# Will this change to a Trainium2 kernel pass its check?

The kernel runs 3 model parts in a row (ditl, mixerb, mamba370) on the 8 cores of one Trainium2 chip. It is written with Tile and Bass and kept as a source tree under src/, which a build step joins into one file. The check builds it, runs it in the instruction-level simulator with the race detector on, and compares the outputs with a reference. The source before the change passes.

## The change

~~~diff
--- a/src/common/memory_map.py
+++ b/src/common/memory_map.py
@@ -54,7 +54,7 @@
 _put("w_v", [128, 8, 128], BF16, "boot", "qkv")
 _put("w_o", [128, 8, 1024], BF16, "boot", "proj")
 _put("w_up", [128, 8, 512], BF16, "boot", "ffn")
-_put("w_dn", [128, 4, 1024], BF16, "boot", "ffn")
+_put("w_dn", [128, 4, 1024], BF16, "boot", "sum0")
 for _i in range(2):
     _put(f"g_t{_i}", [128, 768], BF16, "boot", "sum1")
     _put(f"tu{_i}", [128, 2, 384], BF16, "boot", "sum1")
@@ -80,17 +80,17 @@
 _put("xoT", [128, 8, 64], F32, "norm1", "proj")
 for _h in "ba":
     _put("mixT_" + _h, [128, 8, 32], BF16, "attn", "proj")
-    _put("x1_" + _h, [128, 8, 32], F32, "proj", "sum0")
+    _put("x1_" + _h, [128, 8, 32], F32, "proj", "sum1")
     _put("x1h_" + _h, [128, 8, 32], BF16, "proj", "proj")
     _put("h2_" + _h, [128, 8, 32], BF16, "proj", "ffn")
-    _put("y0_" + _h, [128, 8, 32], BF16, "fin", "sum0")
+    _put("y0_" + _h, [128, 8, 32], BF16, "fin", "min")
 _put("diag", [128, 18, 128], BF16, "boot", "mixing")
 _put("ub", [128, 4, 260], BF16, "boot", "min")
 for _h in "ba":
-    _put("hid_" + _h, [128, 4, 256], BF16, "ffn", "ffn", at=_x - 8192 if _h == "b" else None)
-    _put("part_" + _h, [128, 8, 8, 32], BF16, "ffn", "fin")
+    _put("hid_" + _h, [128, 4, 256], BF16, "ffn", "sum0", at=_x - 8192 if _h == "b" else None)
+    _put("part_" + _h, [128, 8, 8, 32], BF16, "ffn", "tok1")
 _put("y0_rows_b", [128, 2, 1024], BF16, "fin", "tok1", at=BUFFERS["hT"][0])
-_put("y0_rows_a", [128, 2, 1024], BF16, "fin", "sum1")
+_put("y0_rows_a", [128, 2, 1024], BF16, "fin", "end")
 _put("ht", [128, 2, 768], BF16, "tok0", "tok1", at=BUFFERS["w_mod_a"][0])
 _put("u", [128, 3, 768], BF16, "tok0", "tok1")
 _put("x1m", [128, 2, 768], BF16, "tok0", "sum1")
--- a/src/common/mlp.py
+++ b/src/common/mlp.py
@@ -18,10 +18,10 @@
         last = max(m for m in range(len(made)) if banks[m] // 2 == pair)
         sec.free(made[last], prog.banks.pair(pair))
     return made
-def down_parts(prog, sec, w, hid, part, made, groups, whole=None, free=(), hidden=None):
+def down_parts(prog, sec, w, hid, part, made, groups, whole=None, free=()):
     nc, pe, act, dve = prog.nc, prog.pe, prog.act, prog.dve
     last = hid.shape[1] - 1
-    for m in hidden or range(last + 1):
+    for m in range(last + 1):
         pe.after(made[m] if made else None)
         for i, (bank, tiles) in enumerate(groups):
             if m == 0 and i < len(free):
@@ -31,7 +31,6 @@
                 inst = nc.tensor.matmul(out[:, k * N : (k + 1) * N], w[:, m, ft * 128 : (ft + 1) * 128], hid[:, m, :],
                                         start=m == 0 and k == 0, stop=m == last, skip_group_check=True)
             if m < last:
-                sec.hold(pe, prog.banks.pair(bank // 2))
                 continue
             ready = pe.up(inst)
             src = out[:, 0 : len(tiles) * N].rearrange("p (f r t) -> p f r t", f=len(tiles), r=8)
@@ -40,7 +39,5 @@
             lane.after(ready)
             lane.up(nc.vector.tensor_copy(dst, src) if lane is dve else nc.scalar.copy(dst, src))
             sec.hold(lane, prog.banks.pair(bank // 2), whole or part)
-    if hidden and hidden[-1] < last:
-        pe.up(inst)
     sec.hold(pe, w, hid)
 
--- a/src/ditl/ffn.py
+++ b/src/ditl/ffn.py
@@ -14,13 +14,11 @@
             tables.load(prog, "exp")
         sec.hold(prog.act, hid, sb("col_a"))
         sec.hold(prog.pe, h2)
-def down(prog, half, name="", hidden=None):
+def down(prog, half):
     nc, sb, pool = prog.nc, prog.sb, prog.pool
     hid, x1 = sb("hid_" + half), sb("x1_" + half)
-    with prog.section(f"ffn_down_{half}{name}") as sec:
-        down_parts(prog, sec, sb("w_dn"), hid, sb("part_" + half), None, DOWN, hidden=hidden)
-        if hidden and hidden[-1] < 3:
-            return
+    with prog.section("ffn_down_" + half) as sec:
+        down_parts(prog, sec, sb("w_dn"), hid, sb("part_" + half), None, DOWN)
         m = pool.up(nc.gpsimd.tensor_tensor(x1[:], x1[:], along(sb("gated")[:, 1, :], OWN), ALU.add))
         sec.free(m, x1, sb("gated"))
 
--- a/src/ditl/norm1.py
+++ b/src/ditl/norm1.py
@@ -3,7 +3,7 @@
 from src.common.norms import inverse_root, stats_from
 from src.ditl.config import EPS, FT, MEAN, RSTD, VAR
 ALU, ACTF = mybir.AluOpType, mybir.ActivationFunctionType
-WARM_BANK = 4
+WARM_BANK, WARM = 4, {0: 4, 2: 2}
 BANKS = range(4)
 def normalize(prog):
     nc, sb, pe, act, dve = prog.nc, prog.sb, prog.pe, prog.act, prog.dve
@@ -33,14 +33,14 @@
         rooted[3] = root(3, m)
         for j in (2, 1, 3):
             normed[j] = apply(j, rooted[j])
-        warm.keep(prog, sec, WARM_BANK, 3)
+        warm.keep(prog, sec, WARM_BANK, 6)
         for j in (0, 2, 1, 3):
             pe.after(normed[j])
             for ft in range(FT):
                 c = (ft % 2) * 512 + j * 128
                 inst = nc.tensor.transpose(prog.banks.b16(ft // 2)[:, c : c + 128], xh[:, j, ft * 128 : (ft + 1) * 128], sb("ident")[:])
-            if j == 0:
-                warm.keep(prog, sec, WARM_BANK, 4)
+            if j in WARM:
+                warm.keep(prog, sec, WARM_BANK, WARM[j])
         sec.hold(dve, st)
         sec.hold(act, st, sb("eps"))
         sec.free(pe.up(inst), xh, sb("ident"), prog.banks.pair(0), prog.banks.pair(1))
--- a/src/mamba370/layer.py
+++ b/src/mamba370/layer.py
@@ -5,30 +5,28 @@
     sb = prog.sb
     act, dve = prog.act, prog.dve
     with prog.section("mamba") as sec:
-        warm.keep(prog, sec, GATE_BANK, 16)
+        warm.keep(prog, sec, GATE_BANK, 13)
         m_rst, m_tok = norm.roots(prog, sec)
         m_dt = proj.dt(prog, sec)
         u = {GET: proj.u_tile(prog, GET), PUT: proj.u_tile(prog, PUT)}
         softplus = decay.exponent(prog, sec, m_dt, m_tok)
         tables.load(prog, "silu")
         ub = {GET: proj.scale_u(prog, GET, u[GET], m_rst), PUT: proj.scale_u(prog, PUT, u[PUT])}
-        silu = {}
-        for tile, other in ((GET, VAL), (PUT, VAL + 1)):
-            u[other] = proj.u_tile(prog, other)
-            silu[tile] = conv.silu(prog, tile, conv.convolve(prog, tile, (ub[tile], m_rst)))
         gates = proj.gates(prog)
+        silu = {tile: conv.silu(prog, tile, conv.convolve(prog, tile, (ub[tile], m_rst))) for tile in (GET, PUT)}
+        gu = proj.scale_gates(prog, gates)
+        m_sg = conv.silu_gates(prog, gu)
+        u |= {tile: proj.u_tile(prog, tile) for tile in (VAL, VAL + 1)}
         m_dt, m_parts = decay.dt(prog, softplus)
         ub |= {tile: proj.scale_u(prog, tile, u[tile]) for tile in (VAL, VAL + 1)}
         for tile in (VAL, VAL + 1):
             silu[tile] = conv.silu(prog, tile, conv.convolve(prog, tile, (ub[tile],)))
         m_neg = decay.runs(prog, sec, m_parts, ub[VAL + 1])
-        gu = proj.scale_gates(prog, gates)
         dt_read = softplus
         spread = [decay.spread(prog, sec, 0, dt_read), decay.spread(prog, sec, 1, ub[GET])]
         linked = mixing.link(prog, sec, silu[GET], silu[PUT], m_neg)
         m_vdt = mixing.values(prog, sec, m_dt, silu[VAL], silu[VAL + 1])
         mixing.skips(prog)
-        m_sg = conv.silu_gates(prog, gu)
         tables.load(prog, "exp")
         fades = [decay.fade(prog, h, spread[h], m_neg) for h in (0, 1)]
         for h in (2, 3):
--- a/src/mamba370/out.py
+++ b/src/mamba370/out.py
@@ -24,7 +24,7 @@
     n = FT * OWN
     bank = prog.banks.f32(SUM_BANK)
     with prog.section("mamba_sum") as sec:
-        warm.keep(prog, sec, WARM_BANK, 16)
+        warm.keep(prog, sec, WARM_BANK, 8)
         m = add_up(prog, bank[:, 0 : n + OWN], every[:].rearrange("p s f t -> p s (f t)"))
         sec.free(m, every, sb("ident"))
         m = inverse_root(prog, rst[:], bank[:, n : n + OWN], EPS, m)
--- a/src/mixerb/rows.py
+++ b/src/mixerb/rows.py
@@ -9,8 +9,7 @@
     nc, sb, pe, act, dve = prog.nc, prog.sb, prog.pe, prog.act, prog.dve
     st, h, xn, gain = sb("row_stats"), sb("ht"), sb("xn"), sb(f"g_t{block}")
     tables.load(prog, "gelu")
-    if block:
-        warm.keep(prog, sec, WARM_ROWS, 14)
+    warm.keep(prog, sec, WARM_ROWS, 8)
     x = [prog.banks.b16(b)[:, 0:D] for b in ROW_BANKS]
     turned = [pe.up(turn_tile(prog, prog.banks.b16(ROW_BANKS[j]), [every], j)) for j in range(2)]
     counted = columns(prog, sec)
--- a/src/mixerb/sums.py
+++ b/src/mixerb/sums.py
@@ -13,7 +13,8 @@
             for j in range(2):
                 nc.tensor.matmul(bank[:, ft * OWN : (ft + 1) * OWN], x1[:, j, ft * 128 : (ft + 1) * 128], sb("pick")[:, j, :],
                                  start=ft == j == 0, stop=False, skip_group_check=True)
-        warm.keep(prog, sec, WARM_BANK, 13 if block == 0 else 15)
+        if block:
+            warm.keep(prog, sec, WARM_BANK, 12)
         m = add_up(prog, bank, parts[:].rearrange("p s f t -> p s (f t)"), begun=True)
         sec.free(m, x1, parts, sb("pick"), sb("ident"))
         dve.after(m)
--- a/src/schedule.py
+++ b/src/schedule.py
@@ -62,43 +62,43 @@
     ffn.down(prog, "b")
     exchange.scatter("part_b", sb("part_b"))
     ffn.up(prog, "a")
-    ffn.down(prog, "a", "0", (0, 1))
     finish.finish(prog, "b")
     exchange.gather("y0_b", sb("y0_b")[:, 0:6, :])
     enter.stats(prog, 0, sb("y0_b"))
     exchange.gather_rows("stat0", sb("stat_row"))
     token_mix.sums_of_up(prog, 0)
-    ffn.down(prog, "a", "1", (2, 3))
     exchange.let_pass("y0_all_b")
     exchange.gather("y0_rest", sb("y0_b")[:, 6:8, :])
-    exchange.scatter("part_a", sb("part_a"))
 def mixer(prog):
     sb, exchange = prog.sb, prog.exchange
     load_later(prog)
     block.run(prog, 0, sb("y0_all_b"))
     exchange.scatter("partm0", sb("partm0"))
-    finish.finish(prog, "a")
-    output.store(prog, "b")
+    ffn.down(prog, "a")
     token_mix.sums_of_up(prog, 1)
     sums.add(prog, 0, sb("x2_own"))
     exchange.gather("x2", sb("x2_own"))
     enter.stats(prog, 1, sb("x2_own"))
     exchange.gather_rows("stat1", sb("stat_row"))
     exchange.let_pass("x2_all")
-    exchange.gather("y0_a", sb("y0_a"))
+    exchange.scatter("part_a", sb("part_a"))
+    output.store(prog, "b")
     mamba_setup.diagonals(prog)
     block.run(prog, 1, sb("x2_all"))
     exchange.scatter("partm1", sb("partm1"))
-    output.store(prog, "a")
+    finish.finish(prog, "a")
     sums.add(prog, 1, sb("y1"))
     exchange.gather("y1", sb("y1"))
     mamba_norm.stats(prog)
     exchange.gather_rows("rms", sb("rms_row"))
+    exchange.let_pass("y1_all")
+    exchange.gather("y0_a", sb("y0_a"))
     mamba_norm.fold_gain(prog)
 def mamba(prog):
     mamba_layer.run(prog)
     prog.exchange.scatter("partu", prog.sb("partu"))
     mixerb_output.store(prog)
+    output.store(prog, "a")
     mamba_out.finish(prog)
     prog.exchange.gather("y2", prog.sb("y2"))
     mamba_output.store(prog)
~~~

## Review

The diff edits phase lifetimes in src/common/memory_map.py, such as w_dn to sum0 and part_a to tok1, so placement decides whether tiles collide. What do the file's _put calls, fixed offsets and cursor rules say about the tiles around the edited lines?

~~~text
$ cat -n src/common/memory_map.py | sed -n '1,80p'
1	from concourse import mybir
2	from src.common.phases import PHASE
3	F32, BF16 = mybir.dt.float32, mybir.dt.bfloat16
4	SLAB = 212_000
5	BUFFERS = {}
6	_at = {"next": 0}
7	def _put(name, shape, dtype, born, dies, at=None):
8	    size = 4 if dtype == F32 else 2
9	    for d in shape[1:]:
10	        size *= d
11	    off = _at["next"] if at is None else at
12	    BUFFERS[name] = (off, shape, dtype, PHASE[born], PHASE[dies])
13	    _at["next"] = off + size + -size % 32
14	    return _at["next"]
15	_put("ident", [128, 128], BF16, "boot", "end", at=0)
16	_put("zeros", [128, 512], BF16, "boot", "end")
17	_put("steps", [128, 384], BF16, "boot", "end")
18	_put("mask3", [128, 384], BF16, "boot", "end")
19	_put("ones", [128, 128], BF16, "boot", "end")
20	_put("pick32", [128, 2, 32], F32, "boot", "boot")
21	_put("pick", [128, 2, 32], BF16, "boot", "end")
22	_put("b_v", [1, 128], BF16, "boot", "qkv")
23	_put("rows", [1, 1536], BF16, "boot", "sum1")
24	_put("w1", [1, 2, 384], BF16, "attn", "sum1")
25	_put("one", [1, 1], F32, "boot", "end")
26	_put("one_row", [1, 128], F32, "boot", "end")
27	_put("stat_row", [1, 2, 32], F32, "fin", "sum0")
28	_put("rms_row", [1, 1, 32], F32, "sum1", "sum1")
29	_put("ones_row", [1, 512], BF16, "boot", "end")
30	_put("vec_a", [22, 128], BF16, "boot", "attn")
31	_put("vec_m", [48, 128], BF16, "boot", "mod")
32	_put("vec_b", [78, 128], BF16, "boot", "attn")
33	_put("col_a", [128, 22], F32, "boot", "end")
34	_put("col_m", [128, 48], F32, "boot", "qkv")
35	_put("col_b", [128, 78], F32, "boot", "end")
36	_put("eps", [128, 2], F32, "boot", "end")
37	_put("heads", [128, 12], BF16, "boot", "end")
38	_put("skip", [128, 4], F32, "boot", "end")
39	_put("cond_in", [1, 128], BF16, "boot", "mod")
40	_put("cond", [128, 1], BF16, "mod", "mod")
41	_put("mod_mine_a", [128, 16], F32, "mod", "mod")
42	_put("mod_mine_b", [128, 32], F32, "mod", "mod")
43	_put("mod", [128, 48], F32, "norm1", "end")
44	_put("stat1", [128, 4, 16], F32, "norm1", "norm1")
45	_put("gated", [128, 2, 8], F32, "norm1", "end")
46	_put("cen", [128, 8, 32], F32, "proj", "end")
47	_put("sq", [128, 8, 32], BF16, "proj", "end")
48	_put("root", [128, 32], F32, "proj", "end")
49	_put("stat2", [128, 64], F32, "attn", "attn")
50	_put("w_mod_a", [128, 2048], BF16, "boot", "mod", at=16_384)
51	_put("w_mod_b", [128, 4096], BF16, "boot", "mod")
52	_put("w_q", [128, 8, 128], BF16, "boot", "qkv")
53	_put("w_k", [128, 8, 128], BF16, "boot", "qkv")
54	_put("w_v", [128, 8, 128], BF16, "boot", "qkv")
55	_put("w_o", [128, 8, 1024], BF16, "boot", "proj")
56	_put("w_up", [128, 8, 512], BF16, "boot", "ffn")
57	_put("w_dn", [128, 4, 1024], BF16, "boot", "ffn")
58	for _i in range(2):
59	    _put(f"g_t{_i}", [128, 768], BF16, "boot", "sum1")
60	    _put(f"tu{_i}", [128, 2, 384], BF16, "boot", "sum1")
61	    _put(f"td{_i}", [128, 3, 256], BF16, "boot", "sum1")
62	    _put(f"cu{_i}", [128, 6, 384], BF16, "boot", "sum1")
63	    _put(f"cd{_i}", [128, 3, 768], BF16, "boot", "sum1")
64	_put("w_in", [128, 8, 772], BF16, "boot", "min")
65	_put("w_om", [128, 2, 1024], BF16, "boot", "mout")
66	for _i in range(4):
67	    _x = _put(f"x{_i}", [128, 1024], BF16, "boot", "norm1", at=111_744 if _i == 0 else None)
68	_put("xh", [128, 4, 1024], BF16, "norm1", "norm1")
69	_put("hT", [128, 8, 512], BF16, "norm1", "qkv")
70	_put("qT", [128, 512], BF16, "qkv", "attn")
71	_put("kT", [128, 512], BF16, "qkv", "attn")
72	_put("val", [128, 4, 128], BF16, "qkv", "attn")
73	for _i in range(4):
74	    _put(f"prob{_i}", [128, 512], BF16, "attn", "attn")
75	for _i in range(4):
76	    _put(f"probT{_i}", [128, 4, 128], BF16, "attn", "attn")
77	for _i in range(2):
78	    _put(f"mix{_i}", [128, 128], BF16, "attn", "attn")
79	_put("xo", [64, 1024], BF16, "boot", "norm1")
80	_put("xoT", [128, 8, 64], F32, "norm1", "proj")
~~~

The lines show w_mod_a at 16384 (4096 bytes) and w_mod_b, w_q, w_k, w_v, w_o, w_up and w_dn following in cursor order, with x0 at 111744. The later tiles, hid and part included, lie below line 80. Which tiles share w_dn, hid_a, part_a and y0_rows_a bytes?

~~~text
$ cat -n src/common/memory_map.py | sed -n '80,150p'
80	_put("xoT", [128, 8, 64], F32, "norm1", "proj")
81	for _h in "ba":
82	    _put("mixT_" + _h, [128, 8, 32], BF16, "attn", "proj")
83	    _put("x1_" + _h, [128, 8, 32], F32, "proj", "sum0")
84	    _put("x1h_" + _h, [128, 8, 32], BF16, "proj", "proj")
85	    _put("h2_" + _h, [128, 8, 32], BF16, "proj", "ffn")
86	    _put("y0_" + _h, [128, 8, 32], BF16, "fin", "sum0")
87	_put("diag", [128, 18, 128], BF16, "boot", "mixing")
88	_put("ub", [128, 4, 260], BF16, "boot", "min")
89	for _h in "ba":
90	    _put("hid_" + _h, [128, 4, 256], BF16, "ffn", "ffn", at=_x - 8192 if _h == "b" else None)
91	    _put("part_" + _h, [128, 8, 8, 32], BF16, "ffn", "fin")
92	_put("y0_rows_b", [128, 2, 1024], BF16, "fin", "tok1", at=BUFFERS["hT"][0])
93	_put("y0_rows_a", [128, 2, 1024], BF16, "fin", "sum1")
94	_put("ht", [128, 2, 768], BF16, "tok0", "tok1", at=BUFFERS["w_mod_a"][0])
95	_put("u", [128, 3, 768], BF16, "tok0", "tok1")
96	_put("x1m", [128, 2, 768], BF16, "tok0", "sum1")
97	_put("xc", [128, 2, 768], BF16, "chan0", "chan1")
98	_put("hidm", [128, 3, 256], BF16, "chan0", "chan1")
99	_put("hc", [128, 6, 256], BF16, "chan0", "chan1", at=BUFFERS["prob0"][0])
100	_put("xn", [128, 768], BF16, "tok0", "tok1")
101	for _i in range(2):
102	    _put(f"partm{_i}", [128, 8, 6, 32], BF16, f"chan{_i}", f"sum{_i}")
103	_put("x2_own", [128, 6, 32], BF16, "sum0", "sum0")
104	_put("y1", [128, 6, 32], BF16, "sum1", "end")
105	_put("y1_rows", [128, 2, 768], BF16, "min", "end", at=BUFFERS["prob0"][0])
106	_put("row_stats", [128, 6], F32, "tok0", "tok1", at=BUFFERS["stat2"][0])
107	_put("stat3", [128, 2, 20], F32, "tok0", "chan1", at=BUFFERS["stat1"][0])
108	_put("uc", [128, 4, 256], BF16, "min", "mixing", at=BUFFERS["w_o"][0])
109	_put("rst", [128, 256], F32, "min", "min")
110	_put("tok", [128, 2], F32, "min", "min")
111	_put("gu", [128, 2, 256], F32, "min", "min")
112	_put("sg", [128, 2, 256], BF16, "min", "mixing")
113	for _n in ("dt_pre", "dt_low", "dt", "a", "neg_run"):
114	    _put(_n, [128, 2, 4], F32, "min", "mixing")
115	_put("a_parts", [128, 2, 2, 4], BF16, "min", "mixing")
116	_put("rate", [128, 4], F32, "min", "mixing")
117	_put("fade", [128, 4, 384], BF16, "min", "mixing")
118	_put("link", [128, 384], BF16, "min", "mixing")
119	_put("lf", [128, 4, 384], BF16, "mixing", "mixing")
120	_put("vdt", [128, 2, 256], BF16, "mixing", "mixing")
121	for _n in ("m2", "m2g", "sqm"):
122	    _put(_n, [128, 2, 256], BF16, "mixing", "mout")
123	_put("partu", [128, 8, 9, 32], BF16, "mout", "msum")
124	_put("rst2", [128, 32], F32, "msum", "msum")
125	_put("tmp2", [128, 8, 32], F32, "msum", "msum")
126	_put("y2", [128, 8, 32], BF16, "msum", "end")
127	for _n in ("00", "01", "10", "11"):
128	    _put("y2_rows" + _n, [128, 512], BF16, "end", "end", at=BUFFERS["w_o"][0] if _n == "00" else None)
129	_put("mod_all_a", [128, 8, 16], F32, "boot", "end", at=166_400)
130	_put("mod_all_b", [128, 8, 32], F32, "boot", "end")
131	for _h in "ba":
132	    _put("mix_all_" + _h, [128, 8, 32], BF16, "boot", "end")
133	    _put("h2_all_" + _h, [128, 8, 8, 32], BF16, "boot", "end")
134	    _put("part_all_" + _h, [128, 8, 8, 32], BF16, "boot", "end")
135	_put("y0_all_a", [128, 8, 8, 32], BF16, "boot", "end")
136	_put("y0_all_b", [128, 8, 6, 32], BF16, "boot", "end")
137	_put("y0_rest_b", [128, 8, 2, 32], BF16, "boot", "end")
138	_put("stat_all", [1, 2, 8, 32], F32, "boot", "end")
139	_put("rms_all", [1, 1, 8, 32], F32, "boot", "end")
140	_put("partm_all", [128, 8, 6, 32], BF16, "boot", "end")
141	_put("x2_all", [128, 8, 6, 32], BF16, "boot", "end")
142	_put("y1_all", [128, 8, 6, 32], BF16, "boot", "end")
143	_put("partu_all", [128, 8, 9, 32], BF16, "boot", "end")
~~~

Placed by sizes, hid_a is 117888 to 119936, part_a 119936 to 124032, y0_rows_a 132224 to 136320, and w_dn 59392 to 67584. Of the other printed tiles only x3, xh and hT share those bytes. Which src lines use BUFFERS or PHASE?

~~~text
$ grep -rnE 'BUFFERS|PHASE\b|phase|def (hold|free|section|keep|let_pass|scatter|gather|gather_rows|land|up|after)\b|^(from|import) .*(arena|exchange|section)' src
src/ditl/ffn.py:8:def up(prog, half):
src/common/warm.py:5:def keep(prog, sec, bank, n):
src/common/arena.py:2:from src.common.memory_map import BUFFERS, SLAB
src/common/arena.py:10:    spans = [(off, off + _bytes(shape, dtype), born, dies, name) for name, (off, shape, dtype, born, dies) in BUFFERS.items()]
src/common/arena.py:24:            for name, (off, shape, dtype, _, _) in BUFFERS.items()
src/common/lanes.py:7:    def up(self, inst):
src/common/lanes.py:11:    def after(self, *marks):
src/common/lanes.py:24:    def free(self, mark, *tensors):
src/common/lanes.py:26:    def hold(self, lane, *tensors):
src/common/memory_map.py:2:from src.common.phases import PHASE
src/common/memory_map.py:5:BUFFERS = {}
src/common/memory_map.py:12:    BUFFERS[name] = (off, shape, dtype, PHASE[born], PHASE[dies])
src/common/memory_map.py:92:_put("y0_rows_b", [128, 2, 1024], BF16, "fin", "tok1", at=BUFFERS["hT"][0])
src/common/memory_map.py:94:_put("ht", [128, 2, 768], BF16, "tok0", "tok1", at=BUFFERS["w_mod_a"][0])
src/common/memory_map.py:99:_put("hc", [128, 6, 256], BF16, "chan0", "chan1", at=BUFFERS["prob0"][0])
src/common/memory_map.py:105:_put("y1_rows", [128, 2, 768], BF16, "min", "end", at=BUFFERS["prob0"][0])
src/common/memory_map.py:106:_put("row_stats", [128, 6], F32, "tok0", "tok1", at=BUFFERS["stat2"][0])
src/common/memory_map.py:107:_put("stat3", [128, 2, 20], F32, "tok0", "chan1", at=BUFFERS["stat1"][0])
src/common/memory_map.py:108:_put("uc", [128, 4, 256], BF16, "min", "mixing", at=BUFFERS["w_o"][0])
src/common/memory_map.py:128:    _put("y2_rows" + _n, [128, 512], BF16, "end", "end", at=BUFFERS["w_o"][0] if _n == "00" else None)
src/common/phases.py:6:PHASE = {name: i for i, name in enumerate(ORDER)}
src/common/exchange.py:15:    def gather(self, name, mine):
src/common/exchange.py:18:    def scatter(self, name, mine):
src/common/exchange.py:21:    def gather_rows(self, name, mine):
src/common/exchange.py:23:    def let_pass(self, buffer):
src/common/program.py:2:from src.common.arena import Arena
src/common/program.py:5:from src.common.exchange import Exchange
src/common/program.py:20:    def section(self, name):
~~~

The diff moves scatter, gather, finish, down and store calls in src/schedule.py and adds a let_pass on y1_all. What does the unchanged schedule hold up to the start of mixer()?

~~~text
$ cat -n src/schedule.py | sed -n '1,80p'
1	from src.common import consts
2	from src.common.program import Program
3	from src.common.loading import vector_rows
4	from src.ditl import loads as ditl_loads
5	from src.ditl import attention, ffn, finish, mod, norm1, output, own, proj, qkv
6	from src.mamba370 import layer as mamba_layer
7	from src.mamba370 import loads as mamba_loads
8	from src.mamba370 import norm as mamba_norm
9	from src.mamba370 import out as mamba_out
10	from src.mamba370 import output as mamba_output
11	from src.mamba370 import setup as mamba_setup
12	from src.mixerb import block, enter, sums, token_mix
13	from src.mixerb import loads as mixerb_loads
14	from src.mixerb import output as mixerb_output
15	def run(tc, ins, outs):
16	    prog = Program(tc, ins, outs)
17	    with tc.manual_schedule(), prog.exchange.open() as handle:
18	        prog.exchange.attach(handle)
19	        prog.stream.run("loads_vectors", ditl_loads.vectors(prog), "act")
20	        prog.stream.run("loads_first", ditl_loads.first(prog))
21	        consts.first(prog)
22	        mod.first(prog)
23	        prog.exchange.gather("mod_a", prog.sb("mod_mine_a"))
24	        load_own(prog)
25	        load_ditl(prog)
26	        ditl(prog)
27	        mixer(prog)
28	        mamba(prog)
29	def load_ditl(prog):
30	    vec = prog.sb("vec_b")
31	    vectors = vector_rows(vec, mixerb_loads.vectors(prog.ins)) + mamba_loads.vectors(prog, vec)
32	    prog.stream.run("loads_ditl", ditl_loads.rest(prog) + mixerb_loads.rows(prog) + [(vec, vectors)])
33	def load_own(prog):
34	    vec = prog.sb("vec_b")
35	    prog.read_rank("pool")
36	    loads = ditl_loads.sliced(prog, consts.dram(prog.nc)) + [(vec, mamba_loads.own_taps(prog, vec))]
37	    prog.stream.run("loads_own", loads, "pool")
38	def load_later(prog):
39	    prog.read_rank("sp")
40	    loads = mixerb_loads.block(prog, 1) + mamba_loads.all_of(prog) + mamba_loads.own_values(prog)
41	    prog.stream.run("loads_later", loads, after=prog.sb("y0_all_b"))
42	def ditl(prog):
43	    sb, exchange = prog.sb, prog.exchange
44	    consts.columns(prog, "m", 7)
45	    consts.columns(prog, "a", 7)
46	    mod.add_ones(prog)
47	    norm1.normalize(prog)
48	    qkv.project(prog)
49	    attention.attend(prog)
50	    exchange.gather("mod_b", sb("mod_mine_b"))
51	    for half in "ba":
52	        exchange.scatter("mix_" + half, sb("mixT_" + half))
53	    mod.add_rest(prog)
54	    own.biases(prog)
55	    consts.later(prog)
56	    for half in "ba":
57	        proj.project(prog, half)
58	        exchange.gather("h2_" + half, sb("h2_" + half))
59	    consts.columns(prog, "b", 7)
60	    prog.stream.run("loads_block0", mixerb_loads.block(prog, 0), after=sb("h2_all_b"))
61	    ffn.up(prog, "b")
62	    ffn.down(prog, "b")
63	    exchange.scatter("part_b", sb("part_b"))
64	    ffn.up(prog, "a")
65	    ffn.down(prog, "a", "0", (0, 1))
66	    finish.finish(prog, "b")
67	    exchange.gather("y0_b", sb("y0_b")[:, 0:6, :])
68	    enter.stats(prog, 0, sb("y0_b"))
69	    exchange.gather_rows("stat0", sb("stat_row"))
70	    token_mix.sums_of_up(prog, 0)
71	    ffn.down(prog, "a", "1", (2, 3))
72	    exchange.let_pass("y0_all_b")
73	    exchange.gather("y0_rest", sb("y0_b")[:, 6:8, :])
74	    exchange.scatter("part_a", sb("part_a"))
75	def mixer(prog):
76	    sb, exchange = prog.sb, prog.exchange
77	    load_later(prog)
78	    block.run(prog, 0, sb("y0_all_b"))
79	    exchange.scatter("partm0", sb("partm0"))
80	    finish.finish(prog, "a")
~~~

The grep named src/common/arena.py line 10, which builds spans from BUFFERS, and the diff sends part_a and y0_a at new places in the exchange order. How does src/common/exchange.py, where gather and let_pass are defined, order and queue transfers?

~~~text
$ cat -n src/common/exchange.py | sed -n '1,60p'
1	from src.common.names import BUFFER
2	class Exchange:
3	    def __init__(self, prog):
4	        self.prog = prog
5	        self.slot = {name: i for i, name in enumerate(BUFFER)}
6	    def open(self):
7	        outs = [self.prog.sb(name)[:] for name in dict.fromkeys(BUFFER.values())]
8	        return self.prog.tc.collective(replica_groups=[list(range(8))], sems=len(BUFFER), shared_outs=outs)
9	    def attach(self, handle):
10	        self.handle = handle
11	    def _send(self, name, mine, **pattern):
12	        sem, every = self.handle.sems[self.slot[name]], self.prog.sb(BUFFER[name])
13	        inc = self.handle.remote_dma_broadcast_einops(every[:], mine[:], remote_sem=sem, **pattern)
14	        self.handle.wait_inc(sem, inc, acquire=[every[:]])
15	    def gather(self, name, mine):
16	        dims = " ".join("abcd"[: len(mine.shape) - 1])
17	        self._send(name, mine, repeat=f"R p {dims} -> S p R {dims}")
18	    def scatter(self, name, mine):
19	        dims = " ".join("abcd"[: len(mine.shape) - 2])
20	        self._send(name, mine, rearrange=f"R p S {dims} -> S p R {dims}")
21	    def gather_rows(self, name, mine):
22	        self._send(name, mine, repeat="R p w t -> S p w R t")
23	    def let_pass(self, buffer):
24	        nc = self.prog.nc
25	        nc.gpsimd.keepalive_nop([nc.gpsimd.lower_ap(self.prog.sb(buffer)[:])])
~~~

The exchange lines show one semaphore slot per name with sends, and let_pass as a nop on gpsimd. Open hazards: PSUM banks for down of half a, WARM_ROWS in block 0, reordered mamba u and gate banks, and output.store in mamba. Which bank numbers do src lines give?

~~~text
$ grep -rnE '^(DOWN|UP|BANKS|[A-Z_0-9, ]*(BANK|BANKS|WARM|PAIR|SUM|ROWS|GET|VAL)[A-Z_0-9, ]*) *=|WARM_ROWS|GATE_BANK' src
src/ditl/norm1.py:6:WARM_BANK = 4
src/ditl/norm1.py:7:BANKS = range(4)
src/ditl/proj.py:8:BANKS, WARM_BANK = (0, 1), 5
src/ditl/mix.py:3:O_BANKS, T_BANK = (4, 5), 6
src/ditl/output.py:2:BANKS = (6, 7)
src/ditl/norm2.py:4:BANKS = (2, 3)
src/ditl/mod.py:4:BANK, COND_BANK = 6, 4
src/ditl/own.py:6:BANK = 6
src/ditl/finish.py:7:BANK = 0
src/ditl/attention.py:4:S_BANKS, PT_BANKS = (0, 1, 2), (3, 7)
src/ditl/ffn.py:7:UP_BANKS, DOWN = (0, 1, 2, 3), ((4, (0, 1)), (5, (2, 3)), (6, (4, 5)), (7, (6, 7)))
src/ditl/qkv.py:6:Q_BANK, K_BANK, V_BANK = 4, 7, 6
src/ditl/qkv.py:7:WARM_BANK = 5
src/mixerb/config.py:10:ROW_BANKS, STAT_BANK, X1_PAIRS, TURN_BANKS = (6, 7), 5, (3, 0), (2, 3)
src/mixerb/config.py:11:W1_BANK = 2
src/mixerb/config.py:12:ENTER_BANKS = (0, 3)
src/mixerb/config.py:13:WARM_ROWS = 0
src/mixerb/config.py:14:WARM_BANK = 4
src/mixerb/config.py:15:UP_BANKS, SUM_BANK = (4, 5, 6), 2
src/mixerb/config.py:16:DOWN = ((7, (0, 1)), (0, (2, 3)), (1, (4,)), (4, (5,)))
src/mixerb/rows.py:4:from src.mixerb.config import FT, ROW_BANKS, STAT_BANK, WARM_ROWS
src/mixerb/rows.py:13:        warm.keep(prog, sec, WARM_ROWS, 14)
src/mixerb/rows.py:17:    warm.keep(prog, sec, WARM_ROWS, 2)
src/mamba370/proj.py:3:from src.mamba370.config import DT_BANK, GATE_BANK, HEADS, KT, T, U_BANKS, W_DT, W_GATE, W_U
src/mamba370/proj.py:23:    out = prog.banks.f32(GATE_BANK)
src/mamba370/proj.py:34:    src = prog.banks.f32(GATE_BANK)[:, 0 : 2 * T].rearrange("p (i t) -> p i t", i=2)
src/mamba370/norm.py:5:SPREAD_BANK, TOK_BANK = 0, 1
src/mamba370/config.py:8:GET, PUT, VAL = 0, 1, 2
src/mamba370/config.py:10:G_A, TAP_PG, TAP_VAL, G_O = 48, 56, 64, 72
src/mamba370/config.py:12:ENTER_BANK, DT_BANK = 0, 2
src/mamba370/config.py:13:U_BANKS = (3, 4, 5, 6)
src/mamba370/config.py:14:GATE_BANK = 7
src/mamba370/config.py:15:CONV_BANKS = (0, 1, 4, 5)
src/mamba370/config.py:16:RUN_BANK, DECAY_BANKS, LINK_BANK, TURN_BANK, MIX_BANKS = 6, (2, 3), 6, 4, (0, 1)
src/mamba370/config.py:17:OUT, SS_BANK, SUM_BANK = ((2, (0, 1)), (3, (2, 3)), (5, (4, 5)), (7, (6, 7))), 6, 2
src/mamba370/config.py:18:WARM_BANK = 4
src/mamba370/output.py:2:BANKS = ((0, 3), (5, 7))
src/mamba370/layer.py:3:from src.mamba370.config import GATE_BANK, GET, G_O, HEADS, PUT, VAL
src/mamba370/layer.py:8:        warm.keep(prog, sec, GATE_BANK, 16)
src/mamba370/layer.py:39:        warm.keep(prog, sec, GATE_BANK, 4)
~~~

The grep gave ffn DOWN banks 4 to 7, finish bank 0, WARM_ROWS bank 0, ditl output banks 6 and 7, U_BANKS 3 to 6 and CONV_BANKS 0, 1, 4, 5. For the moved scale_gates and u_tile, and for scale_u, which engine reads which bank or rst, and behind which marks, in src/mamba370/proj.py?

~~~text
$ cat -n src/mamba370/proj.py | sed -n '1,60p'
1	from concourse import mybir
2	from src.common.elementwise import across
3	from src.mamba370.config import DT_BANK, GATE_BANK, HEADS, KT, T, U_BANKS, W_DT, W_GATE, W_U
4	ALU = mybir.AluOpType
5	def dt(prog, sec):
6	    nc, sb, pe = prog.nc, prog.sb, prog.pe
7	    y, w, out = sb("y1_all"), sb("w_in"), prog.banks.f32(DT_BANK)
8	    for j in range(2):
9	        for q in range(4):
10	            for ft in range(KT):
11	                inst = nc.tensor.matmul(out[32 * q : 32 * q + 32, j * HEADS : (j + 1) * HEADS], y[:, 4 * j + q, ft, :], w[:, ft, W_DT : W_DT + HEADS],
12	                                        start=ft == 0, stop=ft == KT - 1)
13	    sec.hold(pe, y, w)
14	    return pe.up(inst)
15	def channels(prog, out, first):
16	    nc, pe, y, w = prog.nc, prog.pe, prog.sb("y1_all"), prog.sb("w_in")
17	    for ft in range(KT):
18	        inst = nc.tensor.matmul(out, w[:, ft, first : first + 128], y[:, :, ft, :], start=ft == 0, stop=ft == KT - 1)
19	    return pe.up(inst)
20	def u_tile(prog, tile):
21	    return channels(prog, prog.banks.f32(U_BANKS[tile])[:, 0:T], W_U[tile])
22	def gates(prog):
23	    out = prog.banks.f32(GATE_BANK)
24	    for i in range(2):
25	        m = channels(prog, out[:, i * T : (i + 1) * T], W_GATE + 128 * i)
26	    return m
27	def scale_u(prog, tile, *ready):
28	    nc, sb, dve = prog.nc, prog.sb, prog.dve
29	    dve.after(*ready)
30	    return dve.up(nc.vector.tensor_tensor(sb("ub")[:, tile, 3 : 3 + T], prog.banks.f32(U_BANKS[tile])[:, 0:T], sb("rst")[:], ALU.mult))
31	def scale_gates(prog, *ready):
32	    nc, sb, dve = prog.nc, prog.sb, prog.dve
33	    dve.after(*ready)
34	    src = prog.banks.f32(GATE_BANK)[:, 0 : 2 * T].rearrange("p (i t) -> p i t", i=2)
35	    return dve.up(nc.vector.tensor_tensor(sb("gu")[:], src, across(sb("rst")[:], 2), ALU.mult))
~~~

The lines show scale_u and scale_gates on vector, waiting for passed marks, with rst read unmarked by scale_gates. silu_gates now comes before the silu of VAL, so its mark m_sg no longer stands behind later scalar work. In src/mamba370/mixing.py, which readers wait on which marks?

~~~text
$ cat -n src/mamba370/mixing.py | sed -n '1,80p'
1	from concourse import mybir
2	from src.common.elementwise import along
3	from src.mamba370.config import GET, HEADS, LINK_BANK, MIX_BANKS, PUT, T, TURN_BANK, VAL
4	ALU, ACTF = mybir.AluOpType, mybir.ActivationFunctionType
5	def link(prog, sec, *ready):
6	    nc, sb, pe, dve = prog.nc, prog.sb, prog.pe, prog.dve
7	    uc, out = sb("uc"), prog.banks.f32(LINK_BANK)
8	    pe.after(*ready)
9	    nc.tensor.matmul(out[:, 0:T], uc[:, PUT, 0:128], uc[:, GET, :], start=True, stop=True)
10	    m = pe.up(nc.tensor.matmul(out[:, T : T + 128], uc[:, PUT, 128:256], uc[:, GET, 128:256], start=True, stop=True))
11	    dve.after(m)
12	    return dve.up(nc.vector.tensor_copy(sb("link")[:], out[:, 0:384]))
13	def values(prog, sec, m_dt, *ready):
14	    nc, sb, pe, dve = prog.nc, prog.sb, prog.pe, prog.dve
15	    uc, bank = sb("uc"), prog.banks.b16(TURN_BANK)
16	    pe.after(*ready)
17	    for j in range(2):
18	        for i in range(2):
19	            inst = nc.tensor.transpose(bank[:, j * 256 + i * 128 : j * 256 + (i + 1) * 128], uc[:, VAL + i, j * 128 : (j + 1) * 128], sb("ident")[:])
20	    m = pe.up(inst)
21	    dve.after(m, m_dt)
22	    for j in range(2):
23	        src = bank[:, j * 256 : (j + 1) * 256].rearrange("p (h e) -> p h e", h=HEADS)
24	        dst = sb("vdt")[:, j, :].rearrange("p (h e) -> p h e", h=HEADS)
25	        m = dve.up(nc.vector.tensor_tensor(dst, src, along(sb("dt")[:, j, :], 64), ALU.mult))
26	    return m
27	def weights(prog, head, *ready):
28	    nc, sb, dve = prog.nc, prog.sb, prog.dve
29	    dve.after(*ready)
30	    return dve.up(nc.vector.tensor_tensor(sb("lf")[:, head, :], sb("fade")[:, head, :], sb("link")[:], ALU.mult))
31	def skips(prog):
32	    nc, sb = prog.nc, prog.sb
33	    for i in range(2):
34	        nc.tensor.matmul(prog.banks.f32(MIX_BANKS[i])[:, 0:T], sb("diag")[:, 16 + i, :], sb("uc")[:, VAL + i, :], start=True, stop=True)
35	def heads(prog, i, *ready):
36	    nc, sb, pe = prog.nc, prog.sb, prog.pe
37	    out, vdt, lf = prog.banks.f32(MIX_BANKS[i]), sb("vdt"), sb("lf")
38	    pe.after(*ready)
39	    for h in (2 * i, 2 * i + 1):
40	        rows = slice(64 * (h % 2), 64 * (h % 2) + 64)
41	        nc.tensor.matmul(out[rows, 0:T], vdt[:, 0, h * 64 : (h + 1) * 64], lf[:, h, 0:T], start=False, stop=False, skip_group_check=True)
42	        inst = nc.tensor.matmul(out[rows, 128:T], vdt[:, 1, h * 64 : (h + 1) * 64], lf[:, h, T:384], start=False, stop=True, skip_group_check=True)
43	    return pe.up(inst)
44	def gate(prog, i, g_o, *ready):
45	    nc, sb, act, dve = prog.nc, prog.sb, prog.act, prog.dve
46	    m2 = sb("m2")
47	    dve.after(*ready)
48	    m = dve.up(nc.vector.tensor_tensor(m2[:, i, :], prog.banks.f32(MIX_BANKS[i])[:, 0:T], sb("sg")[:, i, :], ALU.mult))
49	    act.after(m)
50	    squared = act.up(nc.scalar.activation(sb("sqm")[:, i, :], m2[:, i, :], ACTF.Square))
51	    dve.after(m)
52	    return dve.up(nc.vector.tensor_scalar(sb("m2g")[:, i, :], m2[:, i, :], g_o, None, ALU.mult)), squared
~~~

The mixing lines show link, values and heads waiting for passed marks, and skips unmarked after link; the marks passed to gate were not shown. ENTER_BANKS holds bank 0 and finish uses it, while the warm.keep now also opens block 0 there. Where does src free PSUM pairs, and on which lane does it hold them?

~~~text
$ grep -rnE 'banks\.pair\(|ENTER_BANKS\[|nc.tensor.matmul\(prog.banks.f32\(bank|m_sg|def keep' src
src/ditl/norm1.py:46:        sec.free(pe.up(inst), xh, sb("ident"), prog.banks.pair(0), prog.banks.pair(1))
src/ditl/proj.py:33:        sec.free(ready, prog.banks.pair(0))
src/ditl/mod.py:17:        sec.free(m, prog.banks.pair(COND_BANK // 2))
src/ditl/mod.py:26:    sec.free(m, mine, prog.banks.pair(BANK // 2))
src/ditl/finish.py:18:        sec.free(m, prog.banks.pair(BANK // 2))
src/ditl/attention.py:41:        sec.hold(dve, banks.pair(1), banks.pair(3), banks.pair(2))
src/ditl/qkv.py:26:        sec.free(made[3], banks.pair(0))
src/ditl/qkv.py:27:        sec.free(made[1], banks.pair(0))
src/ditl/qkv.py:28:        sec.free(made[7], banks.pair(1))
src/ditl/qkv.py:29:        sec.free(made[5], banks.pair(1))
src/ditl/qkv.py:43:        sec.free(m, sb("kT"), sb("mod"), col, banks.pair(K_BANK // 2))
src/ditl/qkv.py:46:        sec.free(m, sb("qT"), sb("mod"), col, banks.pair(Q_BANK // 2))
src/ditl/qkv.py:56:    sec.free(m, hT, sb("w_v"), sb("b_v"), sb("ones_row"), prog.banks.pair(V_BANK // 2))
src/mixerb/sums.py:21:        sec.free(m, out, prog.banks.pair(SUM_BANK // 2), sb("col_b"))
src/mixerb/token_mix.py:59:        sec.free(m, w1, prog.banks.pair(W1_BANK // 2))
src/common/warm.py:5:def keep(prog, sec, bank, n):
src/common/warm.py:7:    sec.free(prog.pe.up(inst), prog.sb("zeros"), prog.sb("ident"), prog.banks.pair(bank // 2))
src/common/mlp.py:19:        sec.free(made[last], prog.banks.pair(pair))
src/common/mlp.py:34:                sec.hold(pe, prog.banks.pair(bank // 2))
src/common/mlp.py:42:            sec.hold(lane, prog.banks.pair(bank // 2), whole or part)
src/common/consts.py:40:    n, pair = vec.shape[0], prog.banks.pair(bank // 2)
src/common/store.py:15:        sec.free(m, rows, prog.banks.pair(banks[j] // 2))
src/common/store.py:26:    sec.free(m, rows, prog.banks.pair(bank // 2))
src/common/own_norm.py:58:        sec.hold(lane, *{b // 2: prog.banks.pair(b // 2) for b in banks}.values())
src/mamba370/layer.py:31:        m_sg = conv.silu_gates(prog, gu)
src/mamba370/layer.py:43:            g, s = mixing.gate(prog, i, sb("col_b")[:, G_O + i : G_O + i + 1], m, m_sg)
src/mamba370/out.py:36:        sec.hold(dve, y2, y1, rst, tmp, prog.banks.pair(SUM_BANK // 2))
~~~

The grep lists pair frees with marks: warm.py line 7 on pe, finish.py line 18, store.py lines 15 and 26; mlp.py line 42 is a hold on the copying lane; layer.py line 43 gives gate its m_sg. What do free and hold in src/common/lanes.py do?

~~~text
$ cat -n src/common/lanes.py | sed -n '1,60p'
1	from concourse import mybir
2	ENGINES = ("pe", "act", "dve", "pool")
3	class Lane:
4	    def __init__(self, tc, name, engine):
5	        self.name, self.eng, self.n = name, engine, 0
6	        self.sem = tc.alloc_semaphore("lane_" + name)
7	    def up(self, inst):
8	        inst.then_inc(self.sem, 1)
9	        self.n += 1
10	        return (self, self.n)
11	    def after(self, *marks):
12	        for m in marks:
13	            if m is not None:
14	                self.eng.wait_ge(m[0].sem, m[1])
15	class Section:
16	    def __init__(self, prog, name):
17	        self.prog, self.name, self.done, self.held = prog, name, {}, []
18	    def __enter__(self):
19	        for lane in self.prog.lanes:
20	            lane.n = 0
21	        self.guard = self.prog.tc.tile_critical(name=self.name, done=self.done)
22	        self.guard.__enter__()
23	        return self
24	    def free(self, mark, *tensors):
25	        self.done.setdefault((mark[0].sem, mark[1]), []).extend(t[:] for t in tensors)
26	    def hold(self, lane, *tensors):
27	        self.held.append((lane, tensors))
28	    def loaded(self, sem, count, *tensors):
29	        self.done.setdefault((sem, count), []).extend(t[:] for t in tensors)
30	    def __exit__(self, kind, value, trace):
31	        if kind is None:
32	            for lane, tensors in [h for h in self.held if h[0].n]:
33	                self.free((lane, lane.n), *tensors)
34	            for lane in self.prog.lanes:
35	                if lane.n:
36	                    self.done.setdefault((lane.sem, lane.n), [])
37	        return self.guard.__exit__(kind, value, trace)
38	def make_lanes(tc):
39	    nc = tc.nc
40	    return [Lane(tc, n, e) for n, e in zip(ENGINES, (nc.tensor, nc.scalar, nc.vector, nc.gpsimd))]
~~~

Free and hold put completion marks on the tile_critical guard. Separately, y2 is gathered but memory_map lines 129 to 143 hold no y2_all, so a shared landing buffer is possible, and output.store of half a now follows the partu send. Which buffer does the BUFFER table in src/common/names.py give each name?

~~~text
$ grep -rnE . src/common/names.py
1:BUFFER = {
2:    "mod_a": "mod_all_a", "mod_b": "mod_all_b",
3:    "mix_b": "mix_all_b", "mix_a": "mix_all_a",
4:    "h2_b": "h2_all_b", "h2_a": "h2_all_a",
5:    "part_b": "part_all_b", "part_a": "part_all_a",
6:    "y0_b": "y0_all_b", "y0_rest": "y0_rest_b", "y0_a": "y0_all_a",
7:    "stat0": "stat_all", "partm0": "partm_all", "x2": "x2_all",
8:    "stat1": "stat_all", "partm1": "partm_all", "y1": "y1_all",
9:    "rms": "rms_all", "partu": "partu_all", "y2": "h2_all_a",
10:}
~~~

The table lands y2 in h2_all_a, and part_a, y0_a each have their own buffer, so no printed later send rewrites y0_all_a. output.store of half a now uses banks 6 and 7 after the partu send and mixerb_output.store; SS_BANK is 6 and OUT includes 7, while warm.keep frees pair 3 early. Who reads those banks in src/mamba370/out.py?

~~~text
$ cat -n src/mamba370/out.py | sed -n '1,45p'
1	from concourse import mybir
2	from src.common import warm
3	from src.common.elementwise import across
4	from src.common.mlp import down_parts
5	from src.common.norms import inverse_root
6	from src.common.partials import add_up
7	from src.mamba370.config import EPS, FT, OUT, OWN, SS_BANK, SUM_BANK, T, WARM_BANK
8	ALU = mybir.AluOpType
9	CHANNELS = 2048
10	def parts(prog, sec, gated, squares):
11	    nc, sb, pe, act = prog.nc, prog.sb, prog.pe, prog.act
12	    part, ss = sb("partu"), prog.banks.f32(SS_BANK)[:, 0:T]
13	    down_parts(prog, sec, sb("w_om"), sb("m2g"), part[:, :, 0:FT, :], gated, OUT, part)
14	    pe.after(squares[-1])
15	    for i in range(2):
16	        inst = nc.tensor.matmul(ss, sb("ones")[:], sb("sqm")[:, i, :], start=i == 0, stop=i == 1)
17	    act.after(pe.up(inst))
18	    act.up(nc.scalar.mul(part[:, :, FT, :], ss.rearrange("p (r t) -> p r t", r=8), 1.0 / CHANNELS))
19	    sec.hold(pe, sb("ones"))
20	    sec.hold(act, part)
21	def finish(prog):
22	    nc, sb, dve = prog.nc, prog.sb, prog.dve
23	    every, y1, y2, rst, tmp = sb("partu_all"), sb("y1"), sb("y2"), sb("rst2"), sb("tmp2")
24	    n = FT * OWN
25	    bank = prog.banks.f32(SUM_BANK)
26	    with prog.section("mamba_sum") as sec:
27	        warm.keep(prog, sec, WARM_BANK, 16)
28	        m = add_up(prog, bank[:, 0 : n + OWN], every[:].rearrange("p s f t -> p s (f t)"))
29	        sec.free(m, every, sb("ident"))
30	        m = inverse_root(prog, rst[:], bank[:, n : n + OWN], EPS, m)
31	        dve.after(m)
32	        m = dve.up(nc.vector.tensor_tensor(tmp[:], bank[:, 0:n].rearrange("p (f t) -> p f t", f=FT), across(rst[:], FT), ALU.mult))
33	        dve.after(m)
34	        dve.up(nc.vector.tensor_tensor(y2[:, 0:6, :], tmp[:, 0:6, :], y1[:], ALU.add))
35	        dve.up(nc.vector.tensor_tensor(y2[:, 6:8, :], tmp[:, 6:8, :], y1[:, 0:2, :], ALU.add))
36	        sec.hold(dve, y2, y1, rst, tmp, prog.banks.pair(SUM_BANK // 2))
37	        sec.hold(prog.act, sb("eps"), rst)
~~~

The last lines show scalar reading SS_BANK 6 and down_parts handling OUT banks through line 42 of src/common/mlp.py; which lane copies bank 7 was not shown, so that point stays open. Unread code includes the warm.keep in block 0 of rows.py, conv.py and the tile_critical guard.

## Verdict

1. The change delays half a: down to after block 0, finish to after block 1, the y0_a gather to the end of mixer(), before fold_gain, and its store to mamba(). It also changes warm.keep calls and moves the mamba gates.
2. Memory: hid_a is at 117888 to 119936, part_a at 119936 to 124032, y0_rows_a at 132224 to 136320, w_dn at 59392 to 67584. The printed map places there only x3, xh and hT, which die by qkv. Closed.
3. Landing buffers: names.py gives part_a and y0_a their own buffers; y2 lands in h2_all_a, not y0_all_a. Closed.
4. Pool order: let_pass on x2_all and y1_all follows, in program order, the x2 and stat1 sends and the y1 and rms sends respectively, so no printed line makes a peer wait on a later send. Likely no cycle.
5. Mamba: scale_gates follows scale_u of GET on vector, which waited for m_rst. The u tiles of VAL and VAL + 1 use banks 5 and 6; conv of VAL and VAL+1 uses banks 4 and 5, behind ub marks. link, values and gate take their own marks. conv.py stayed unread.
6. PSUM across sections: marks go to tile_critical through free and hold; down_parts holds its pairs on the copying lane.
7. Open: bank 0 in rows.py for block 0, already warmed at line 17, and pair 3 after partu, where scalar reads bank 6. This weighs most; it is likely covered by the section guard.

Forecast: passes.

## The check

~~~text
tile_stack_ditl_mixerb_mamba370.py: 56 modules, 1777 lines
Relative error of output 0 in the simulator: 2.312e-03
Relative error of output 1 in the simulator: 5.175e-03
Relative error of output 2 in the simulator: 6.724e-03
1 passed
~~~

## What the pass rests on

The check passed, so the open PSUM points did not fail it. The moved scale_gates in src/mamba370/layer.py now stands in program order right after the convolutions and silu of GET and PUT, and its gates mark may be what orders its read of bank 7. Does src/mamba370/conv.py add any vector wait between scale_u of PUT and scale_gates?

~~~text
$ grep -rnE . src/mamba370/conv.py
1:from concourse import mybir
2:from src.mamba370.config import CONV_BANKS, T
3:ACTF = mybir.ActivationFunctionType
4:def convolve(prog, tile, ready):
5:    nc, sb, pe = prog.nc, prog.sb, prog.pe
6:    out = prog.banks.f32(CONV_BANKS[tile])[:, 0:T]
7:    pe.after(*ready)
8:    for tap in range(4):
9:        inst = nc.tensor.matmul(out, sb("diag")[:, 4 * tile + tap, :], sb("ub")[:, tile, tap : tap + T], start=tap == 0, stop=tap == 3)
10:    return pe.up(inst)
11:def silu(prog, tile, ready):
12:    nc, sb, act = prog.nc, prog.sb, prog.act
13:    act.after(ready)
14:    return act.up(nc.scalar.activation(sb("uc")[:, tile, :], prog.banks.f32(CONV_BANKS[tile])[:, 0:T], ACTF.Silu))
15:def silu_gates(prog, ready):
16:    nc, sb, act = prog.nc, prog.sb, prog.act
17:    act.after(ready)
18:    return act.up(nc.scalar.activation(sb("sg")[:].rearrange("p i t -> p (i t)"), sb("gu")[:].rearrange("p i t -> p (i t)"), ACTF.Silu))
~~~

The mark gates is passed to scale_gates, and gates is sent by tensor after the u tiles of GET and PUT. What order and which marks does the changed src/mamba370/layer.py give to scale_u, gates, scale_gates and silu_gates?

~~~text
$ cat -n src/mamba370/layer.py | sed -n '1,55p'
1	from src.common import tables, warm
2	from src.mamba370 import conv, decay, mixing, norm, out, proj
3	from src.mamba370.config import GATE_BANK, GET, G_O, HEADS, PUT, VAL
4	def run(prog):
5	    sb = prog.sb
6	    act, dve = prog.act, prog.dve
7	    with prog.section("mamba") as sec:
8	        warm.keep(prog, sec, GATE_BANK, 13)
9	        m_rst, m_tok = norm.roots(prog, sec)
10	        m_dt = proj.dt(prog, sec)
11	        u = {GET: proj.u_tile(prog, GET), PUT: proj.u_tile(prog, PUT)}
12	        softplus = decay.exponent(prog, sec, m_dt, m_tok)
13	        tables.load(prog, "silu")
14	        ub = {GET: proj.scale_u(prog, GET, u[GET], m_rst), PUT: proj.scale_u(prog, PUT, u[PUT])}
15	        gates = proj.gates(prog)
16	        silu = {tile: conv.silu(prog, tile, conv.convolve(prog, tile, (ub[tile], m_rst))) for tile in (GET, PUT)}
17	        gu = proj.scale_gates(prog, gates)
18	        m_sg = conv.silu_gates(prog, gu)
19	        u |= {tile: proj.u_tile(prog, tile) for tile in (VAL, VAL + 1)}
20	        m_dt, m_parts = decay.dt(prog, softplus)
21	        ub |= {tile: proj.scale_u(prog, tile, u[tile]) for tile in (VAL, VAL + 1)}
22	        for tile in (VAL, VAL + 1):
23	            silu[tile] = conv.silu(prog, tile, conv.convolve(prog, tile, (ub[tile],)))
24	        m_neg = decay.runs(prog, sec, m_parts, ub[VAL + 1])
25	        dt_read = softplus
26	        spread = [decay.spread(prog, sec, 0, dt_read), decay.spread(prog, sec, 1, ub[GET])]
27	        linked = mixing.link(prog, sec, silu[GET], silu[PUT], m_neg)
28	        m_vdt = mixing.values(prog, sec, m_dt, silu[VAL], silu[VAL + 1])
29	        mixing.skips(prog)
30	        tables.load(prog, "exp")
31	        fades = [decay.fade(prog, h, spread[h], m_neg) for h in (0, 1)]
32	        for h in (2, 3):
33	            spread.append(decay.spread(prog, sec, h, fades[h - 2]))
34	            fades.append(decay.fade(prog, h, spread[h]))
35	        lf = [mixing.weights(prog, h, fades[h], linked) for h in range(HEADS)]
36	        prog.pe.after(gu)
37	        warm.keep(prog, sec, GATE_BANK, 4)
38	        gated, squares = [], []
39	        for i in range(2):
40	            m = mixing.heads(prog, i, lf[2 * i + 1], m_vdt)
41	            g, s = mixing.gate(prog, i, sb("col_b")[:, G_O + i : G_O + i + 1], m, m_sg)
42	            gated.append(g)
43	            squares.append(s)
44	        out.parts(prog, sec, gated, squares)
45	        tables.load(prog, "exp")
46	        work = [sb(n) for n in ("rst", "tok", "ub", "gu", "uc", "sg", "dt_pre", "dt_low", "dt", "a", "a_parts", "rate", "neg_run",
47	                                "fade", "link", "lf", "vdt", "m2", "m2g", "sqm", "diag", "col_b", "ident")]
48	        for lane in prog.lanes:
49	            sec.hold(lane, *work)
50	        for lane in (act, dve):
51	            sec.hold(lane, *prog.banks.pairs)
~~~

conv.py has waits for tensor and scalar, none for vector, so vector meets scale_gates after scale_u of PUT, whose mark on tensor precedes gates; layer.py lines 50 and 51 hold the pairs on act and dve, closing the pair 3 point. Through which view does src/common/warm.py write bank 7 beforehand?

~~~text
$ grep -rnE . src/common/warm.py
1:def fill(prog, out, n):
2:    for _ in range(n):
3:        inst = prog.nc.tensor.matmul(out, prog.sb("ident")[:], prog.sb("zeros")[:], start=True, stop=True)
4:    return inst
5:def keep(prog, sec, bank, n):
6:    inst = fill(prog, prog.banks.f32(bank), n)
7:    sec.free(prog.pe.up(inst), prog.sb("zeros"), prog.sb("ident"), prog.banks.pair(bank // 2))
~~~

The bank views f32, b16 and pair are used side by side on bank 7. How do the src lines that define them map these views onto tensors, so that a read of bytes left by the warm-up can be classed?

~~~text
$ grep -rnE 'def (f32|b16|pair|pairs)\b|self\.(pairs|_f32|_b16)|psum|PSUM' src/common
src/common/banks.py:6:        self.pairs = [nc.alloc_psum_tensor(f"pair{i}", [128, 2 * WORDS], F32) for i in range(4)]
src/common/banks.py:7:    def pair(self, i):
src/common/banks.py:8:        return self.pairs[i]
src/common/banks.py:9:    def f32(self, bank):
src/common/banks.py:10:        return self.pairs[bank // 2][:, bank % 2 * WORDS : (bank % 2 + 1) * WORDS]
src/common/banks.py:11:    def b16(self, bank):
src/common/banks.py:14:        return self.pairs[i][:].rearrange("p (b c) -> p b c", b=2)[:, :, :cols]
~~~

warm.py writes through the f32 view and banks.py maps f32 and pair onto the same tensor, so a stale read would still meet its own tensor's bytes. Without the gates mark, does the check report vector reading bank 7 while tensor writes it?

The mark gates, passed to scale_gates at line 17 of src/mamba370/layer.py, is what makes vector wait until tensor has written both gate products to bank 7. The change puts scale_gates ahead of the u_tile calls of VAL and VAL + 1, whose marks come after gates on tensor. Before it, vector has waited for u[PUT], which precedes gates. Without the mark, vector should read bank 7 while the gate matmuls still run, and the race detector should report that read against the write.

~~~diff
--- a/src/mamba370/layer.py
+++ b/src/mamba370/layer.py
@@ -14,7 +14,7 @@
         ub = {GET: proj.scale_u(prog, GET, u[GET], m_rst), PUT: proj.scale_u(prog, PUT, u[PUT])}
         gates = proj.gates(prog)
         silu = {tile: conv.silu(prog, tile, conv.convolve(prog, tile, (ub[tile], m_rst))) for tile in (GET, PUT)}
-        gu = proj.scale_gates(prog, gates)
+        gu = proj.scale_gates(prog)
         m_sg = conv.silu_gates(prog, gu)
         u |= {tile: proj.u_tile(prog, tile) for tile in (VAL, VAL + 1)}
         m_dt, m_parts = decay.dt(prog, softplus)
~~~

Likely a data race: the build should succeed and the simulator's race detector should raise RaceCondition on bank 7, between a gate matmul on tensor and the vector multiply in scale_gates.

~~~text
tile_stack_ditl_mixerb_mamba370.py: 56 modules, 1777 lines
E   concourse.bass_interp.WorkerRaceCondition: Worker process crashed during simulation: 1 (exit code 1), 2 (exit code 1), 3 (exit code 1), 4 (exit code 1), 5 (exit code 1), 6 (exit code 1), 7 (exit code 1), 8 (exit code 1)
E   Worker 1 raised bass_rust.PsumBankConflict: PSUM bank conflict (core 0): DVE READ(pair3) and the earlier PE WRITE(pair3) both use PSUM bank 7, partitions 0-31, and nothing orders them: the earlier instruction is PE instruction #1189 and engine DVE is only synchronized with PE instructions through #1180. Two engines may not access one 2048-byte PSUM bank within the same 32-partition quadrant at the same time, reads included and whether or not their bytes overlap (here partitions 0-127 on PE and 0-127 on DVE): the bank is one single-ported RAM per partition and the hardware does not arbitrate. On trn2 the NEFF runs to completion and NRT reports TRAINIUM_NC_ERROR_TYPE_PSUM_COLLISION (NRT_EXEC_COMPLETED_WITH_ERR, code 1004), a colliding read can return corrupted data and a colliding Activation or DVE write is mostly dropped; measured for every pairing of a PE write, an Activation read or write and a DVE read or write in one block, clean across quadrants and across banks. Order the two with a semaphore wait, or put them on different banks. (neuron-cc's scheduler fences such pairs, in 
E   Prior Instruction I-2457 :  PE Matmult out=[dt.float32@pair3_set+768:[[1024, 128], [1, 256]]] in=[dt.bfloat16@timed_kernel/y1_all_244_set+64:[[1536, 128], [192, 8], [1, 32]], dt.bfloat16@timed_kernel/w_in_147_set+2184:[[6176, 128], [1, 128]]] start_tensor_calc=False stop_tensor_calc=False tile_size=(128, 128) tile_position=(0, 0)  layer=timed_kernel
E   Current Instruction I-2477 : DVE TensorTensor out=[dt.float32@timed_kernel/gu_205_set:[[512, 128], [1, 512]]] in=[dt.float32@pair3_set+512:[[1024, 128], [1, 512]], dt.float32@timed_kernel/rst_203_set:[[256, 128], [0, 2], [1, 256]]] op=AluOpType.mult  update:S[lane_dve]++1 layer=timed_kernel
E   Prior WRITE AP: PhysicalAccessPattern(ap=[[1024, 128], [1, 256]], offset=768, dtype=dt.float32, dynamic_ap_info=None, memref='pair3', memsetref='pair3_set', shape_register=None, bass_ap=None)
E   Current READ AP: PhysicalAccessPattern(ap=[[1024, 128], [1, 512]], offset=512, dtype=dt.float32, dynamic_ap_info=None, memref='pair3', memsetref='pair3_set', shape_register=None, bass_ap=None)
E   Prior Instruction Traceback:
E     File "test_sim_stack_ditl_mixerb_mamba370.py", line 1161, in test_tile_stack_ditl_mixerb_mamba370
E       _rtest()
E     File "test_sim_stack_ditl_mixerb_mamba370.py", line 867, in test_tile_stack_ditl_mixerb_mamba370
E       _ret = tile_stack_ditl_mixerb_mamba370_kernel(tc, ins, outs)
E     File "src/main.py:8, in tile_stack_ditl_mixerb_mamba370_kernel
E       schedule__run(tc, ins, outs)
E     File "src/schedule.py:28, in schedule__run
E       schedule__mamba(prog)
E     File "src/schedule.py:98, in schedule__mamba
E       mamba370_layer__run(prog)
E     File "src/mamba370/layer.py:15, in mamba370_layer__run
E       gates = mamba370_proj__gates(prog)
E     File "src/mamba370/proj.py:25, in mamba370_proj__gates
E       m = mamba370_proj__channels(prog, out[:, i * mamba370_config__T : (i + 1) * mamba370_config__T], mamba370_config__W_GATE + 128 * i)
E     File "src/mamba370/proj.py:18, in mamba370_proj__channels
E       inst = nc.tensor.matmul(out, w[:, ft, first : first + 128], y[:, :, ft, :], start=ft == 0, stop=ft == mamba370_config__KT - 1)
E   Current Instruction Traceback:
E     File "test_sim_stack_ditl_mixerb_mamba370.py", line 1161, in test_tile_stack_ditl_mixerb_mamba370
E       _rtest()
E     File "test_sim_stack_ditl_mixerb_mamba370.py", line 867, in test_tile_stack_ditl_mixerb_mamba370
E       _ret = tile_stack_ditl_mixerb_mamba370_kernel(tc, ins, outs)
E     File "src/main.py:8, in tile_stack_ditl_mixerb_mamba370_kernel
E       schedule__run(tc, ins, outs)
E     File "src/schedule.py:28, in schedule__run
E       schedule__mamba(prog)
E     File "src/schedule.py:98, in schedule__mamba
E       mamba370_layer__run(prog)
E     File "src/mamba370/layer.py:17, in mamba370_layer__run
E       gu = mamba370_proj__scale_gates(prog)
E     File "src/mamba370/proj.py:35, in mamba370_proj__scale_gates
E       return dve.up(nc.vector.tensor_tensor(sb("gu")[:], src, common_elementwise__across(sb("rst")[:], 2), mamba370_proj__ALU.mult))
E   (The other workers' errors are in this exception's `raised`, and on stderr.)
1 failed
~~~

## Why

One order on which the pass rests is in src/mamba370/layer.py: scale_gates receives the mark gates, so vector waits on lane_pe until tensor has written both gate products to bank 7 (pair3). The try that removed only this mark failed: nothing ordered the vector read in scale_gates after a gate matmul's write to that bank; the matmul was PE instruction #1189, and vector was synchronized with tensor only through #1180. The runs do not isolate the moved sends, the later ffn.down of half a, the changed warm.keep calls or the lifetimes in src/common/memory_map.py.

The try's forecast named RaceCondition; worker 1 raised PsumBankConflict, reported inside WorkerRaceCondition.

In both versions that passed, scale_gates took the gates mark before reading bank 7, and the version without that mark failed on that read.

Read before the verdict: src/common/memory_map.py:1-80, src/common/memory_map.py:80-150, src/schedule.py:1-80, src/common/exchange.py:1-60, src/mamba370/proj.py:1-60, src/mamba370/mixing.py:1-80, src/common/lanes.py:1-60, src/mamba370/out.py:1-45.
